# Will this change to a Trainium2 kernel pass its check?

The kernel runs 3 model parts in a row (gptneo, yuan, nllbd) on the 8 cores of one Trainium2 chip. It is written with Tile and Bass and kept as a source tree under src/, which a build step joins into one file. The check builds it, runs it in the instruction-level simulator with the race detector on, and compares the outputs with a reference. The source before the change passes.

## The change

~~~diff
--- a/src/common/arena.py
+++ b/src/common/arena.py
@@ -36,7 +36,8 @@
     )),
     (E, 8192, (*((f"turn{i}", [128, 256], F32) for i in (1, 2, 3, 4)),)),
     (E, 8192, (
-        ("p0", [128, 128, 8], BF16), ("p1", [128, 128, 8], BF16), ("pd0", [128, 8, 128], BF16), ("pd1", [128, 8, 128], BF16),
+        ("p0", [128, 128], F32), ("p1", [128, 128], F32), ("pn", [128, 256], BF16), ("pt", [128, 256], BF16),
+        ("pd", [128, 8, 256], BF16),
     )),
     (E, 8192, (("y1_all", [128, 8, 256], BF16),)),
     (E + 8192, 16384, (("spread", [128, 8, 1024], BF16),)),
@@ -53,8 +54,7 @@
         ("w_o", [128, 16, 256], BF16), ("cos", [128, 128], F32), ("sin", [128, 64], F32),
         ("ms", [128, 1], F32), ("rs", [128, 1], F32), ("q16", [128, 256], BF16), ("v16", [128, 256], BF16),
         ("s_new", [128, 2], F32), ("p_new", [128, 2], F32), ("shift", [128, 2], F32), ("sum", [128, 2], F32), ("tot", [128, 2], F32),
-        ("of8", [128, 8], F32), ("mask", [128, 128], F32), ("inv0", [128, 128], BF16), ("inv1", [128, 128], BF16),
-        ("diag0", [128, 128], BF16), ("diag1", [128, 128], BF16),
+        ("own8", [128, 8], F32), ("rsq", [128, 1], F32), ("diag0", [128, 128], BF16), ("diag1", [128, 128], BF16),
         ("mixt", [128, 256], BF16), ("mixes", [128, 8, 256], BF16), ("y1", [128, 256], BF16),
         ("gb3f", [128, 6, 8], F32), ("own3", [7, 128], BF16), ("wide3", [2, 1024], BF16), ("up3", [4, 128], BF16),
     )),
--- a/src/common/consts.py
+++ b/src/common/consts.py
@@ -11,18 +11,15 @@
     k.pool.memset(at["mhalf"][:, :], -0.5).then_inc(boot, 1)
     k.pool.memset(at["ones"][:, :], 1.0).then_inc(boot, 1)
     k.pool.wait_ge(boot, 4)
-    k.pool.tensor_copy(at["perm"][:, :].rearrange("p (j g i) -> p j g i", j=4, i=2), at["ident"][:, :].rearrange("p (g j i) -> p j g i", j=4, i=2)).then_inc(boot, 1)
-    k.pool.tensor_copy(at["unperm"][:, :].rearrange("p (g j i) -> p g j i", j=4, i=2), at["ident"][:, :].rearrange("p (j g i) -> p g j i", j=4, i=2)).then_inc(boot, 1)
+    k.pool.tensor_copy(at["perm"][:, :].rearrange("p (f g) -> p f g", f=4), at["ident"][:, :].rearrange("p (g f) -> p f g", f=4)).then_inc(boot, 1)
+    k.pool.tensor_copy(at["unperm"][:, :].rearrange("p (g f) -> p g f", f=4), at["ident"][:, :].rearrange("p (f g) -> p g f", f=4)).then_inc(boot, 1)
 def later(k):
-    at, mask = k.at, k.sem["mask"]
+    at = k.at
     k.dve.memset(at["spread"][:, :, :], 0.0).then_inc(k.sem["spread"], 1)
     k.dve.wait_ge(k.sem["boot"], BOOT)
     k.dve.tensor_reduce(
-        at["of8"][:, :], at["ident"][:, :].rearrange("q (p f) -> q f p", f=8), axis=k.x_axis, op=OP.add
-    ).then_inc(mask, 1)
-    k.dve.wait_ge(mask, 1)
-    of8 = at["of8"][:, :].rearrange("p (j i) -> p j i", i=2).unsqueeze(2).broadcast_to([128, 4, 16, 2])
-    k.dve.tensor_copy(at["mask"][:, :].rearrange("p (j g i) -> p j g i", j=4, i=2), of8).then_inc(mask, 1)
+        at["own8"][:, :], at["ident"][:, :].rearrange("q (c p) -> q c p", c=8), axis=k.x_axis, op=OP.add
+    ).then_inc(k.sem["mask"], 1)
 def causal(k, neg):
     mask = k.at["causal"]
     k.pool.memset(mask[:, :], 0.0).then_inc(k.sem["causal"], 1)
--- a/src/common/names.py
+++ b/src/common/names.py
@@ -9,7 +9,7 @@
     "sum_pe", "sum_act", "sum_dve",
     "got_parts", "got_y0t", "got_y0",
     "kt_pe", "kt_act", "kt_dve", "rms", "qkv_pe", "qkv_act", "rot_dve", "qt_pe", "spread",
-    "sc_pe", "pt_pe", "soft_dve0", "soft_act0", "soft_dve1", "soft_act1", "pv_pe", "mix_act", "w_o", "o_pe", "o_act",
+    "sc_pe", "soft_dve", "soft_act", "pv_pe", "mix_act", "w_o", "o_pe", "o_act",
     "got_mix", "got_y1",
     "small3", "pick", "causal", "mem_pe", "mem_act", "mem_dve", "ln", "ln_pe", "ln_act", "ln_dve", "proj_pe", "proj_act", "proj_dve",
     "at_pe", "at_dve", "at_act", "mix3", "merge_pe", "merge", "mlp_pe", "mlp_act", "mlp_dve", "own3", "fin_pe", "fin_dve",
--- a/src/nllbd/memory.py
+++ b/src/nllbd/memory.py
@@ -6,15 +6,14 @@
     for i in range(config.MEM_LOADS, config.MEM_LOADS + 5):
         k.pe.wait_ge(sem[f"ring{i % RING}"], LOAD * (i // RING + 1))
     k.pe.wait_ge(sem["pick"], 1)
-    k.pe.wait_ge(sem["soft_act0"], 2)
-    k.pe.wait_ge(sem["soft_act1"], 2)
-    k.pe.wait_ge(sem["soft_dve0"], 8)
+    k.pe.wait_ge(sem["kt_act"], 16)
+    k.pe.wait_ge(sem["kt_dve"], 16)
     for a in range(3):
         if a == 2:
             k.pe.wait_ge(sem["mem_act"], 1)
-        pe.transposes(k, a % 2, [at["mem"][:, a, t::8] for t in range(8)]).then_inc(sem["mem_pe"], 1)
+        pe.transposes(k, 4 + a % 2, [at["mem"][:, a, t::8] for t in range(8)]).then_inc(sem["mem_pe"], 1)
         out = at["memt"][:, :, a * 128 : a * 128 + 128]
-        tile = k.bank16(a % 2).rearrange("p (t n) -> p t n", t=8)
+        tile = k.bank16(4 + a % 2).rearrange("p (t n) -> p t n", t=8)
         if a % 2:
             k.dve.wait_ge(sem["mem_pe"], a + 1)
             k.dve.tensor_copy(out, tile).then_inc(sem["mem_dve"], 1)
@@ -24,7 +23,7 @@
     k.pe.wait_ge(sem["mem_act"], 2)
     k.pe.wait_ge(sem["mem_dve"], 1)
     everything = slice(0, 128)
-    keys = k.bank[4][:, 0:384]
+    keys = k.bank[6][:, 0:384]
     pe.chain(k, keys, [(at["w_ck"][:, t, :], at["memt"][:, t, :]) for t in range(8)], stop=False, skip_group_check=True)
     for a in range(3):
         row = bias.along_partitions(k, at["own3"], 4, everything)
@@ -33,10 +32,10 @@
     for a in range(3):
         pairs = [(at["memt"][:, t, a * 128 : a * 128 + 128], at["w_cv"][:, t, :]) for t in range(8)]
         pairs.append(bias.along_columns(k, at["own3"], 5, everything))
-        mm = pe.chain(k, k.bank[5][:, a * 128 : a * 128 + 128], pairs)
+        mm = pe.chain(k, k.bank[7][:, a * 128 : a * 128 + 128], pairs)
     mm.then_inc(sem["mem_pe"], 1)
     k.act.wait_ge(sem["mem_pe"], 4)
     k.act.activation(at["kct"][:, :], keys, ACT.Copy).then_inc(sem["mem_act"], 1)
     k.dve.wait_ge(sem["mem_pe"], 5)
-    k.dve.tensor_copy(at["vc"][:, :], k.bank[5][:, 0:384]).then_inc(sem["mem_dve"], 1)
+    k.dve.tensor_copy(at["vc"][:, :], k.bank[7][:, 0:384]).then_inc(sem["mem_dve"], 1)
 
--- a/src/schedule.py
+++ b/src/schedule.py
@@ -10,9 +10,8 @@
 from src.yuan import load as yuan_load
 def store(k):
     flat = [k.at[f"y{i}_all"][:, :, :].rearrange("p a c -> p (a c)") for i in range(3)]
-    rows = k.outs[0][:, :].rearrange("(g j i) c -> j g i c", j=4, i=2)
-    for j in range(4):
-        k.act.dma_start(rows[j, :, :, :], flat[0][32 * j : 32 * j + 32, :])
+    for f in range(4):
+        k.act.dma_start(k.outs[0][f::4, :], flat[0][32 * f : 32 * f + 32, :])
     k.sp.dma_start(k.outs[2][:, :], flat[2])
     k.sp.dma_start(k.outs[1][:, :], flat[1])
 def gptneo_layer(k):
@@ -42,12 +41,9 @@
             keys.emit(k, n)
         if n >= 2:
             scores.emit(k, n - 2)
-        if n == 20:
-            soft.emit(k, 0)
-    soft.emit(k, 1)
+    soft.emit(k)
     memory.emit(k)
-    for h in range(2):
-        values.emit(k, h)
+    values.emit(k)
     output.emit(k)
 def nllbd_layer(k):
     at, sem = k.at, k.sem
--- a/src/yuan/keys.py
+++ b/src/yuan/keys.py
@@ -2,13 +2,14 @@
 from src.common.names import ACT, LOAD, RING
 from src.yuan import config
 def emit(k, n):
-    at, sem, i = k.at, k.sem, config.KEY_LOADS + n
+    at, sem, i, bank = k.at, k.sem, config.KEY_LOADS + n, 4 + n % 4
     k.pe.wait_ge(sem[f"ring{i % RING}"], LOAD * (i // RING + 1))
-    k.pe.wait_ge(sem["kt_dve" if n % 2 else "kt_act"], n // 2)
+    if n >= 4:
+        k.pe.wait_ge(sem["kt_dve" if n % 2 else "kt_act"], n // 2 - 1)
     tiles = [at["kv"][:, n, r * 128 : r * 128 + 128] for r in range(8)]
-    pe.transposes(k, 6 + n % 2, tiles).then_inc(sem["kt_pe"], 1)
-    out = at["kt"][:, n, :].rearrange("p (f r c) -> p f r c", f=8, r=8)
-    tile = k.bank16(6 + n % 2).rearrange("p (r c f) -> p f r c", f=8, r=8)
+    pe.transposes(k, bank, tiles).then_inc(sem["kt_pe"], 1)
+    out = at["kt"][:, n, :].rearrange("p (c r s) -> p c r s", c=8, r=8)
+    tile = k.bank16(bank).rearrange("p (r c s) -> p c r s", c=8, r=8)
     if n % 2:
         k.dve.wait_ge(sem["kt_pe"], n + 1)
         k.dve.tensor_copy(out, tile).then_inc(sem["kt_dve"], 1)
--- a/src/yuan/load.py
+++ b/src/yuan/load.py
@@ -1,6 +1,5 @@
-def block(past, n):
-    head = past[:, n // 16, :, :].rearrange("(g f) (p r) e -> g p f (r e)", f=8, r=8)
-    return head[n % 16, :, :, :]
+def blocks(past):
+    return past[:, :, :, :].rearrange("(g f) h (p r) e -> g (f h p) (r e)", f=4, r=8)
 def projections(k):
     out = []
     for c, n in enumerate("qkv"):
@@ -8,11 +7,11 @@
         out += [(k.at["w_qkv"][:, c, r : r + 2, :], src[:, r : r + 2, :], None) for r in (0, 2, 4, 6)]
     return out
 def keys(k):
-    past = k.ins["yuan_k_past"][:, :, :, :]
-    return [(k.at["kv"][:, n, :], block(past, n), None if n else ("got_y0t", 16)) for n in range(32)]
+    past = blocks(k.ins["yuan_k_past"])
+    return [(k.at["kv"][:, n, :], past[n, :, :], None if n else ("got_y0t", 16)) for n in range(32)]
 def values(k):
-    past = k.ins["yuan_v_past"][:, :, :, :]
-    return [(k.at["kv"][:, n, :], block(past, n), ("kt_pe", n + 1)) for n in range(32)]
+    past = blocks(k.ins["yuan_v_past"])
+    return [(k.at["kv"][:, n, :], past[n, :, :], ("kt_pe", n + 1)) for n in range(32)]
 def small(k):
     cos, sin = k.ins["yuan_cos"][0:1, :], k.ins["yuan_sin"][0:1, :]
     return [(k.at["turns"][:, 64 * i : 64 * i + 64], src) for i, src in enumerate((cos, cos, sin))]
--- a/src/yuan/output.py
+++ b/src/yuan/output.py
@@ -2,11 +2,11 @@
 from src.common.names import ACT
 def emit(k):
     at, sem = k.at, k.sem
-    k.pool.wait_ge(sem["mix_act"], 2)
+    k.pool.wait_ge(sem["mix_act"], 1)
     exchange.gather(k, at["mixes"][:, :, :], at["mixt"][:, :], "got_mix")
     k.pe.wait_ge(sem["w_o"], 16 * 4)
     k.pe.wait_ge(sem["qkv_act"], 1)
-    acc = k.bank[0][:, 0:256]
+    acc = k.bank[3][:, 0:256]
     k.pe.matmul(acc, at["unperm"][:, :], at["y0"][:, :], start=True, stop=False)
     k.pe.wait_ge(sem["got_mix"], exchange.ALL)
     for t in range(16):
--- a/src/yuan/project.py
+++ b/src/yuan/project.py
@@ -11,6 +11,8 @@
     ).then_inc(sem["rms"], 1)
     k.pool.wait_ge(sem["rms"], 2)
     k.pool.tensor_tensor(at["rs"][:, :], at["ms"][:, :], at["mhalf"][:, :], OP.pow).then_inc(sem["rms"], 1)
+    k.dve.wait_ge(sem["rms"], 3)
+    k.dve.tensor_scalar(at["rsq"][:, :], at["rs"][:, :], config.SCALE, None, op0=OP.mult).then_inc(sem["rms"], 1)
     k.pe.wait_ge(sem["got_y0t"], exchange.ALL)
     for t in range(16):
         xt = at["msgs0"][:, t // 2, t % 2 * 64 : t % 2 * 64 + 64].bitcast(BF16)
--- a/src/yuan/rotate.py
+++ b/src/yuan/rotate.py
@@ -1,11 +1,10 @@
 from src.common.names import OP
 SPREAD, SCORE = 9, 13
-def products(k, bank, t1, t2):
+def products(k, bank, rs, t1, t2):
     at, d = k.at, k.sem["rot_dve"]
     x = bank[:, 0:256].rearrange("p (h t e) -> p h t e", h=2, t=2)
     cos = at["cos"][:, :].unsqueeze(1).broadcast_to([128, 2, 128])
     sin = at["sin"][:, :].unsqueeze(1).broadcast_to([128, 2, 64])
-    rs = at["rs"][:, 0:1]
     k.dve.scalar_tensor_tensor(t1, bank[:, 0:256].rearrange("p (h e) -> p h e", h=2), rs, cos, OP.mult, OP.mult).then_inc(d, 1)
     k.dve.scalar_tensor_tensor(t2[:, :, 0, :], x[:, :, 1, :], rs, sin, OP.mult, OP.mult).then_inc(d, 1)
     k.dve.scalar_tensor_tensor(t2[:, :, 1, :], x[:, :, 0, :], rs, sin, OP.mult, OP.mult).then_inc(d, 1)
@@ -17,9 +16,9 @@
     at, sem, d = k.at, k.sem, k.sem["rot_dve"]
     split = lambda name: at[name][:, :].rearrange("p (h t e) -> p h t e", h=2, t=2)
     k.dve.wait_ge(sem["vec_dve"], 3)
-    k.dve.wait_ge(sem["rms"], 3)
+    k.dve.wait_ge(sem["rms"], 4)
     k.dve.wait_ge(sem["qkv_pe"], 1)
-    products(k, k.bank[3], at["turn1"][:, :].rearrange("p (h e) -> p h e", h=2), split("turn2"))
+    products(k, k.bank[3], at["rsq"][:, 0:1], at["turn1"][:, :].rearrange("p (h e) -> p h e", h=2), split("turn2"))
     k.dve.wait_ge(d, 3)
     halves(k, split("q16"), split("turn1"), split("turn2"))
     k.pe.wait_ge(d, 5)
@@ -28,7 +27,7 @@
             k.bank16(2)[:, h * 128 : h * 128 + 128], at["q16"][:, h * 128 : h * 128 + 128], at["ident"][:, :]
         ).then_inc(sem["qt_pe"], 1)
     k.dve.wait_ge(sem["qkv_pe"], 2)
-    products(k, k.bank[4], at["turn3"][:, :].rearrange("p (h e) -> p h e", h=2), split("turn4"))
+    products(k, k.bank[4], at["rs"][:, 0:1], at["turn3"][:, :].rearrange("p (h e) -> p h e", h=2), split("turn4"))
     k.dve.wait_ge(sem["qt_pe"], 2)
     k.dve.wait_ge(sem["spread"], 1)
     k.dve.tensor_copy(at["spread"][:, :, 0::33], k.bank16(2)[:, 0:256].rearrange("p (w m) -> p w m", m=32)).then_inc(d, 1)
--- a/src/yuan/scores.py
+++ b/src/yuan/scores.py
@@ -1,17 +1,17 @@
 from src.yuan import rotate
 def emit(k, n):
-    at, sem, h, g = k.at, k.sem, n // 16, n % 16
+    at, sem = k.at, k.sem
     if n == 0:
         k.pe.wait_ge(sem["rot_dve"], rotate.SPREAD)
     k.pe.wait_ge(sem["kt_dve" if n % 2 else "kt_act"], n // 2 + 1)
-    for m in (2 * g, 2 * g + 1):
-        for j in range(4):
-            f = 2 * j + m % 2
+    for h in range(2):
+        for f in range(4):
+            c = 2 * f + h
             mm = k.pe.matmul(
-                k.bank[h][32 * j : 32 * j + 32, 0:128],
-                at["spread"][:, 4 * h + j, m * 32 : m * 32 + 32], at["kt"][:, n, f * 128 : f * 128 + 128],
-                start=m == 0, stop=m == 31, tile_position=(0, 32 * j),
+                k.bank[h][32 * f : 32 * f + 32, 0:128],
+                at["spread"][:, 4 * h + f, n * 32 : n * 32 + 32], at["kt"][:, n, c * 128 : c * 128 + 128],
+                start=n == 0, stop=n == 31, tile_position=(0, 32 * f),
             )
-    if g == 15:
-        mm.then_inc(sem["sc_pe"], 1)
+        if n == 31:
+            mm.then_inc(sem["sc_pe"], 1)
 
--- a/src/yuan/soft.py
+++ b/src/yuan/soft.py
@@ -1,44 +1,39 @@
 from src.common import softmax
 from src.common.names import ACT, OP
-from src.yuan import config, rotate
-def emit(k, h):
-    at, sem, d, a = k.at, k.sem, k.sem[f"soft_dve{h}"], k.sem[f"soft_act{h}"]
-    new, shift, tot = at["s_new"][:, h : h + 1], at["shift"][:, h : h + 1], at["tot"][:, h : h + 1]
-    p8, scale = at[f"p{h}"], config.SCALE
-    scores = k.bank[h][:, 0:128]
-    k.dve.wait_ge(sem["sc_pe"], h + 1)
+from src.yuan import rotate
+EXPANDED, DIAGONAL = 17, 19
+def emit(k):
+    at, sem, d, a = k.at, k.sem, k.sem["soft_dve"], k.sem["soft_act"]
+    col = lambda name, h: at[name][:, h : h + 1]
+    scores = [k.bank[h][:, 0:128] for h in range(2)]
     k.dve.wait_ge(sem["rot_dve"], rotate.SCORE)
-    k.dve.reduce_max(shift, scores, axis=k.x_axis).then_inc(d, 1)
-    k.dve.wait_ge(d, 1)
-    k.dve.tensor_scalar(shift, shift, new, -scale, op0=OP.max, op1=OP.mult).then_inc(d, 1)
-    k.act.wait_ge(d, 2)
-    softmax.exp(k, p8[:, :, :], scores.unsqueeze(2).broadcast_to([128, 128, 8]), shift, scale, at["sum"][:, h : h + 1], a)
-    k.act.activation(at["p_new"][:, h : h + 1], new, ACT.Exp, bias=shift, scale=scale).then_inc(a, 1)
-    k.dve.wait_ge(a, 2)
-    k.dve.tensor_scalar(
-        tot, at["sum"][:, h : h + 1], 0.125, at["p_new"][:, h : h + 1], op0=OP.mult, op1=OP.add
-    ).then_inc(d, 1)
-    k.dve.wait_ge(d, 3)
-    k.dve.reciprocal(tot, tot).then_inc(d, 1)
-    k.dve.wait_ge(d, 4)
-    k.dve.tensor_scalar(at[f"inv{h}"][:, :], at["ident"][:, :], tot, None, op0=OP.mult).then_inc(d, 1)
-    k.dve.tensor_scalar(
-        at[f"diag{h}"][:, :], at["unperm"][:, :], at["p_new"][:, h : h + 1], tot,
-        op0=OP.mult, op1=OP.mult,
-    ).then_inc(d, 1)
-    k.pe.wait_ge(d, 5)
-    for r in range(8):
-        mm = k.pe.matmul(
-            k.bank[4 + 2 * h + r // 4][:, r % 4 * 128 : r % 4 * 128 + 128],
-            p8[:, r * 16 : r * 16 + 16, :].rearrange("p a b -> p (a b)"), at[f"inv{h}"][:, :],
-        )
-        if r % 4 == 3:
-            mm.then_inc(sem["pt_pe"], 1)
-    k.dve.wait_ge(sem["mask"], 2)
-    for half in range(2):
-        k.dve.wait_ge(sem["pt_pe"], 2 * h + half + 1)
-        k.dve.tensor_tensor(
-            at[f"pd{h}"][:, 4 * half : 4 * half + 4, :], k.bank[4 + 2 * h + half][:, :].rearrange("p (r c) -> p r c", r=4),
-            at["mask"][:, :].unsqueeze(1).broadcast_to([128, 4, 128]), OP.mult,
+    for h in range(2):
+        k.dve.wait_ge(sem["sc_pe"], h + 1)
+        k.dve.reduce_max(col("shift", h), scores[h], axis=k.x_axis).then_inc(d, 1)
+    for h in range(2):
+        k.dve.wait_ge(d, h + 1)
+        k.dve.tensor_scalar(col("shift", h), col("shift", h), col("s_new", h), -1.0, op0=OP.max, op1=OP.mult).then_inc(d, 1)
+    for h in range(2):
+        k.act.wait_ge(d, h + 3)
+        softmax.exp(k, at[f"p{h}"][:, :], scores[h], col("shift", h), 1.0, col("sum", h), a)
+        k.act.activation(col("p_new", h), col("s_new", h), ACT.Exp, bias=col("shift", h)).then_inc(a, 1)
+    k.dve.wait_ge(a, 4)
+    k.dve.tensor_tensor(at["tot"][:, :], at["sum"][:, :], at["p_new"][:, :], OP.add).then_inc(d, 1)
+    k.dve.wait_ge(d, 5)
+    k.dve.reciprocal(at["tot"][:, :], at["tot"][:, :]).then_inc(d, 1)
+    k.dve.wait_ge(d, 6)
+    for h in range(2):
+        out = at["pn"][:, :].rearrange("p (r h s) -> p h r s", r=8, h=2)[:, h, :, :]
+        k.dve.tensor_scalar(
+            out, at[f"p{h}"][:, :].rearrange("p (r s) -> p r s", r=8), col("tot", h), None, op0=OP.mult
+        ).then_inc(d, 1)
+    k.dve.wait_ge(d, 8)
+    k.dve.transpose(at["pt"][:, :], at["pn"][:, :]).then_inc(d, 1)
+    k.dve.wait_ge(d, 9)
+    for c in range(8):
+        k.dve.tensor_scalar(at["pd"][:, c, :], at["pt"][:, :], at["own8"][:, c : c + 1], None, op0=OP.mult).then_inc(d, 1)
+    for h in range(2):
+        k.dve.tensor_scalar(
+            at[f"diag{h}"][:, :], at["unperm"][:, :], col("p_new", h), col("tot", h), op0=OP.mult, op1=OP.mult
         ).then_inc(d, 1)
 
--- a/src/yuan/values.py
+++ b/src/yuan/values.py
@@ -1,26 +1,26 @@
 from src.common.names import ACT, LOAD, RING
-from src.yuan import config
-def emit(k, h):
+from src.yuan import config, soft
+def emit(k):
     at, sem = k.at, k.sem
-    bank = k.bank[2 + h]
-    k.pe.wait_ge(sem["qkv_act"], 1)
-    k.pe.wait_ge(sem[f"soft_dve{h}"], 6)
-    k.pe.matmul(
-        bank[:, 0:128], at["v16"][:, h * 128 : h * 128 + 128], at[f"diag{h}"][:, :], start=True, stop=False,
-        skip_group_check=True,
-    )
-    k.pe.wait_ge(sem[f"soft_dve{h}"], 8)
-    for g in range(16):
-        i = config.VALUE_LOADS + 16 * h + g
+    mix = k.bank[2][:, 0:256].rearrange("p (h g f) -> p g f h", h=2, f=4)
+    k.pe.wait_ge(sem["soft_dve"], soft.EXPANDED)
+    for g in range(32):
+        i = config.VALUE_LOADS + g
         k.pe.wait_ge(sem[f"ring{i % RING}"], LOAD * (i // RING + 1))
         for r in range(8):
-            weights = at[f"pd{h}"][:, r, :].rearrange("p (j g i) -> p j g i", j=4, i=2)
-            mm = k.pe.matmul(
-                bank[:, 8 * g : 8 * g + 8].rearrange("p (j i) -> p j i", i=2),
-                at["kv"][:, 16 * h + g, r * 128 : r * 128 + 128], weights[:, :, g, :],
-                start=False, stop=g == 15 and r == 7, skip_group_check=True,
+            weights = at["pd"][:, :, r * 32 + g].rearrange("p (f h) -> p f h", h=2)
+            k.pe.matmul(
+                mix[:, g, :, :], at["kv"][:, g, r * 128 : r * 128 + 128], weights,
+                start=g == 0 and r == 0, stop=False, skip_group_check=True,
             )
+    k.pe.wait_ge(sem["qkv_act"], 1)
+    k.pe.wait_ge(sem["soft_dve"], soft.DIAGONAL)
+    for h in range(2):
+        mm = k.pe.matmul(
+            k.bank[2][:, h * 128 : h * 128 + 128], at["v16"][:, h * 128 : h * 128 + 128], at[f"diag{h}"][:, :],
+            start=False, stop=h == 1, skip_group_check=True,
+        )
     mm.then_inc(sem["pv_pe"], 1)
-    k.act.wait_ge(sem["pv_pe"], h + 1)
-    k.act.activation(at["mixt"][:, h * 128 : h * 128 + 128], bank[:, 0:128], ACT.Copy).then_inc(sem["mix_act"], 1)
+    k.act.wait_ge(sem["pv_pe"], 1)
+    k.act.activation(at["mixt"][:, :], k.bank[2][:, 0:256], ACT.Copy).then_inc(sem["mix_act"], 1)
 
~~~

## Review

In src/schedule.py the diff replaces the two soft.emit calls, one of them inside the key loop, by one call after the loop, and the two values.emit calls by one; it also changes the banks used by keys, memory, values and output. This look reads around that hunk: in what order are the emitters called, and what stands between the projection, the rotation, the keys and the scores?

~~~text
$ cat -n src/schedule.py | sed -n '1,75p'
1	from src.common import bias, consts, exchange, stream
2	from src.gptneo import down, finish, load, norm, up
3	from src.nllbd import attend, memory, merge, mlp, project as nllbd_project
4	from src.nllbd import config as nllbd
5	from src.nllbd import finish as nllbd_finish
6	from src.nllbd import load as nllbd_load
7	from src.nllbd import norm as nllbd_norm
8	from src.nllbd import vectors as nllbd_vectors
9	from src.yuan import keys, output, project, rotate, scores, soft, values, vectors
10	from src.yuan import load as yuan_load
11	def store(k):
12	    flat = [k.at[f"y{i}_all"][:, :, :].rearrange("p a c -> p (a c)") for i in range(3)]
13	    rows = k.outs[0][:, :].rearrange("(g j i) c -> j g i c", j=4, i=2)
14	    for j in range(4):
15	        k.act.dma_start(rows[j, :, :, :], flat[0][32 * j : 32 * j + 32, :])
16	    k.sp.dma_start(k.outs[2][:, :], flat[2])
17	    k.sp.dma_start(k.outs[1][:, :], flat[1])
18	def gptneo_layer(k):
19	    stream.batch(k, "rows", load.rows(k), k.act)
20	    stream.batch(k, "small", load.small(k), k.act)
21	    loads = load.up(k) + yuan_load.projections(k) + load.down(k) + yuan_load.keys(k) + nllbd_load.memory(k)
22	    stream.feed(k, 0, loads + yuan_load.values(k) + nllbd_load.loads(k))
23	    consts.make(k)
24	    norm.emit(k)
25	    stream.batch(k, "cos", yuan_load.small(k), k.pool)
26	    stream.batch(k, "small3", nllbd_load.small(k), k.pool)
27	    consts.later(k)
28	    up.emit(k)
29	    down.emit(k)
30	    vectors.emit(k)
31	    nllbd_vectors.emit(k)
32	    finish.emit(k)
33	def yuan_layer(k):
34	    project.emit(k)
35	    rotate.emit(k)
36	    bias.make(k)
37	    consts.causal(k, nllbd.NEG)
38	    stream.batch(k, "w_o", yuan_load.w_o(k), k.pool)
39	    exchange.gather(k, k.at["y0_all"][:, :, :], k.at["y0"][:, :], "got_y0")
40	    for n in range(34):
41	        if n < 32:
42	            keys.emit(k, n)
43	        if n >= 2:
44	            scores.emit(k, n - 2)
45	        if n == 20:
46	            soft.emit(k, 0)
47	    soft.emit(k, 1)
48	    memory.emit(k)
49	    for h in range(2):
50	        values.emit(k, h)
51	    output.emit(k)
52	def nllbd_layer(k):
53	    at, sem = k.at, k.sem
54	    x = at["y1_all"][:, 0:4, :].rearrange("p a c -> p (a c)")
55	    k.dve.wait_ge(sem["got_y1"], exchange.ALL)
56	    k.pe.wait_ge(sem["got_y1"], exchange.ALL)
57	    k.pe.wait_ge(sem["causal"], 2)
58	    nllbd_norm.emit(k, 0, x)
59	    nllbd_project.own(k)
60	    k.pe.wait_ge(sem["proj_act"], 1)
61	    k.pe.wait_ge(sem["proj_dve"], 1)
62	    attend.emit(k, 0, at["qkt"][:, 0:128], at["qkt"][:, 128:256], [at["v3"]], at["mixt3"][:, :], at["mixes3"][:, :, :], "got_mix3")
63	    merge.emit(k, 0, at["mixes3"], "got_mix3", x, at["x2"])
64	    nllbd_norm.emit(k, 1, at["x2"])
65	    nllbd_project.cross(k)
66	    k.pe.wait_ge(sem["proj_act"], 2)
67	    vc = [at["vc"][:, j * 128 : j * 128 + 128] for j in range(3)]
68	    attend.emit(k, 1, at["qct"][:, :], at["kct"][:, :], vc, at["mixtc"][:, :], at["mixesc"][:, :, :], "got_mixc")
69	    merge.emit(k, 1, at["mixesc"], "got_mixc", at["x2"], at["x3"])
70	    nllbd_finish.own_columns(k)
71	    nllbd_norm.emit(k, 2, at["x3"])
72	    mlp.up(k)
73	    mlp.down(k)
74	    nllbd_finish.emit(k)
75	def run(k):
~~~

With the change, the emitters run in the order project, rotate, keys with scores two behind, soft, memory, values, output. Hazards: keys.emit now writes banks 4 to 7, while rotate reads bank 4. Line 34 leads to src/yuan/project.py: which banks does the projection fill, and who reads them?

~~~text
$ cat -n src/yuan/project.py | sed -n '1,45p'
1	from src.common import exchange
2	from src.common.names import ACT, BF16, LOAD, OP, RING
3	from src.yuan import config
4	def emit(k):
5	    at, sem = k.at, k.sem
6	    k.dve.wait_ge(sem["got_y0t"], exchange.ALL)
7	    k.dve.tensor_reduce(at["ms"][:, :], at["msgs0"][:, :, 128], axis=k.x_axis, op=OP.add).then_inc(sem["rms"], 1)
8	    k.dve.wait_ge(sem["rms"], 1)
9	    k.dve.tensor_scalar(
10	        at["ms"][:, :], at["ms"][:, :], 1.0 / config.WIDTH, config.EPS, op0=OP.mult, op1=OP.add
11	    ).then_inc(sem["rms"], 1)
12	    k.pool.wait_ge(sem["rms"], 2)
13	    k.pool.tensor_tensor(at["rs"][:, :], at["ms"][:, :], at["mhalf"][:, :], OP.pow).then_inc(sem["rms"], 1)
14	    k.pe.wait_ge(sem["got_y0t"], exchange.ALL)
15	    for t in range(16):
16	        xt = at["msgs0"][:, t // 2, t % 2 * 64 : t % 2 * 64 + 64].bitcast(BF16)
17	        for c in range(3):
18	            i = config.W_LOADS + 4 * c + t // 4
19	            if t % 4 == 0:
20	                k.pe.wait_ge(sem[f"ring{i % RING}"], LOAD * (i // RING + 1))
21	            w = at["w_qkv"][:, c, t // 2, t % 2 * 256 : t % 2 * 256 + 256]
22	            mm = k.pe.matmul(k.bank[3 + c][:, 0:256], xt, w, start=t == 0, stop=t == 15)
23	            if t == 15:
24	                mm.then_inc(sem["qkv_pe"], 1)
25	    k.act.wait_ge(sem["rms"], 3)
26	    k.act.wait_ge(sem["qkv_pe"], 3)
27	    k.act.activation(at["v16"][:, :], k.bank[5][:, 0:256], ACT.Copy, scale=at["rs"][:, :]).then_inc(sem["qkv_act"], 1)
~~~

Line 22 puts q, k and v in banks 3, 4 and 5; line 27 has ACT read bank 5. The changed keys.emit lets blocks 0 and 1 write banks 4 and 5 after a ring wait alone. Following project.emit, this look reads src/yuan/rotate.py: when does DVE read bank 4, and what does PE wait for in that file?

~~~text
$ cat -n src/yuan/rotate.py | sed -n '1,60p'
1	from src.common.names import OP
2	SPREAD, SCORE = 9, 13
3	def products(k, bank, t1, t2):
4	    at, d = k.at, k.sem["rot_dve"]
5	    x = bank[:, 0:256].rearrange("p (h t e) -> p h t e", h=2, t=2)
6	    cos = at["cos"][:, :].unsqueeze(1).broadcast_to([128, 2, 128])
7	    sin = at["sin"][:, :].unsqueeze(1).broadcast_to([128, 2, 64])
8	    rs = at["rs"][:, 0:1]
9	    k.dve.scalar_tensor_tensor(t1, bank[:, 0:256].rearrange("p (h e) -> p h e", h=2), rs, cos, OP.mult, OP.mult).then_inc(d, 1)
10	    k.dve.scalar_tensor_tensor(t2[:, :, 0, :], x[:, :, 1, :], rs, sin, OP.mult, OP.mult).then_inc(d, 1)
11	    k.dve.scalar_tensor_tensor(t2[:, :, 1, :], x[:, :, 0, :], rs, sin, OP.mult, OP.mult).then_inc(d, 1)
12	def halves(k, out, t1, t2):
13	    d = k.sem["rot_dve"]
14	    k.dve.tensor_tensor(out[:, :, 0, :], t1[:, :, 0, :], t2[:, :, 0, :], OP.subtract).then_inc(d, 1)
15	    k.dve.tensor_tensor(out[:, :, 1, :], t1[:, :, 1, :], t2[:, :, 1, :], OP.add).then_inc(d, 1)
16	def emit(k):
17	    at, sem, d = k.at, k.sem, k.sem["rot_dve"]
18	    split = lambda name: at[name][:, :].rearrange("p (h t e) -> p h t e", h=2, t=2)
19	    k.dve.wait_ge(sem["vec_dve"], 3)
20	    k.dve.wait_ge(sem["rms"], 3)
21	    k.dve.wait_ge(sem["qkv_pe"], 1)
22	    products(k, k.bank[3], at["turn1"][:, :].rearrange("p (h e) -> p h e", h=2), split("turn2"))
23	    k.dve.wait_ge(d, 3)
24	    halves(k, split("q16"), split("turn1"), split("turn2"))
25	    k.pe.wait_ge(d, 5)
26	    for h in range(2):
27	        k.pe.transpose(
28	            k.bank16(2)[:, h * 128 : h * 128 + 128], at["q16"][:, h * 128 : h * 128 + 128], at["ident"][:, :]
29	        ).then_inc(sem["qt_pe"], 1)
30	    k.dve.wait_ge(sem["qkv_pe"], 2)
31	    products(k, k.bank[4], at["turn3"][:, :].rearrange("p (h e) -> p h e", h=2), split("turn4"))
32	    k.dve.wait_ge(sem["qt_pe"], 2)
33	    k.dve.wait_ge(sem["spread"], 1)
34	    k.dve.tensor_copy(at["spread"][:, :, 0::33], k.bank16(2)[:, 0:256].rearrange("p (w m) -> p w m", m=32)).then_inc(d, 1)
35	    k.dve.wait_ge(d, 8)
36	    halves(k, split("turn1"), split("turn3"), split("turn4"))
37	    k.dve.wait_ge(d, 11)
38	    k.dve.tensor_tensor(at["turn2"][:, :], at["q16"][:, :], at["turn1"][:, :], OP.mult).then_inc(d, 1)
39	    k.dve.wait_ge(d, 12)
40	    k.dve.tensor_reduce(
41	        at["s_new"][:, :], at["turn2"][:, :].rearrange("p (h e) -> p h e", h=2), axis=k.x_axis, op=OP.add
42	    ).then_inc(d, 1)
~~~

Lines 30 to 34 show DVE reading bank 4 to steps 6 to 8 of rot_dve, while PE at line 25 waits for 5 only. Does any further PE wait or other pe-prefixed statement lie between that point and the keys, in bias.make, consts.causal, stream.batch or exchange.gather?

~~~text
$ grep -rnE 'k\.pe\.(wait_ge|matmul|transpose|dma|nop)|def (make|causal|batch|gather|transposes|feed|chain|bank16)|bank16 =|bank =' src/common
src/common/bias.py:1:def make(k):
src/common/kit.py:10:        self.bank = [tc.nc.alloc_psum_tensor(f"bank{i}", [128, 512], names.F32) for i in range(8)]
src/common/kit.py:12:    def bank16(self, i):
src/common/stream.py:3:def feed(k, first, loads):
src/common/stream.py:10:def batch(k, sem, loads, engine):
src/common/consts.py:3:def make(k):
src/common/consts.py:26:def causal(k, neg):
src/common/vectors.py:3:    return k.pe.matmul(out, row[:, i::step], k.at["ident"][0:n, 0:n])
src/common/vectors.py:5:    return k.pe.matmul(out, k.at["ones"][:, :], row)
src/common/exchange.py:3:def gather(k, out, src, sem):
src/common/pe.py:1:def chain(k, out, pairs, start=True, stop=True, **how):
src/common/pe.py:3:        mm = k.pe.matmul(out, lhst, rhs, start=start and n == 0, stop=stop and n == len(pairs) - 1, **how)
src/common/pe.py:5:def transposes(k, bank, tiles, first=0):
src/common/pe.py:7:        mm = k.pe.transpose(k.bank16(bank)[:, n * 128 : n * 128 + 128], tile, k.at["ident"][:, :])
~~~

No k.pe.wait_ge stands in src/common; pe.transposes, at src/common/pe.py line 5, carries none. The ring wait in keys.emit remains as a possible guard of banks 4 and 5. Following stream.feed from schedule line 22: what does a load wait for before it is issued, and can that imply rotation?

~~~text
$ cat -n src/common/stream.py | sed -n '1,30p'
1	from src.common.names import LOAD, RING
2	AHEAD = 6
3	def feed(k, first, loads):
4	    for i, (dst, src, gate) in enumerate(loads, first):
5	        if gate:
6	            k.sp.wait_ge(k.sem[gate[0]], gate[1])
7	        if i >= AHEAD:
8	            k.sp.wait_ge(k.sem[f"ring{(i - AHEAD) % RING}"], LOAD * ((i - AHEAD) // RING + 1))
9	        k.sp.dma_start(dst, src).then_inc(k.sem[f"ring{i % RING}"], LOAD)
10	def batch(k, sem, loads, engine):
11	    for dst, src in loads:
12	        engine.dma_start(dst, src).then_inc(k.sem[sem], 16)
~~~

The diff makes keys blocks 0 and 1 write banks 4 and 5 while rot_dve and qkv_act mark the end of the reads of those banks. Where in src does anything wait on rot_dve or qkv_act, and where are the counts of the other changed semaphores waited on?

~~~text
$ grep -rnE 'rot_dve|qkv_act|soft_act|soft_dve|"rms"|"mask"|"pt_pe"|kt_act|kt_dve|KEY_LOADS|VALUE_LOADS|W_LOADS|MEM_LOADS|RING =' src
src/nllbd/config.py:5:MEM_LOADS = END_KEYS
src/nllbd/memory.py:6:    for i in range(config.MEM_LOADS, config.MEM_LOADS + 5):
src/nllbd/memory.py:9:    k.pe.wait_ge(sem["soft_act0"], 2)
src/nllbd/memory.py:10:    k.pe.wait_ge(sem["soft_act1"], 2)
src/nllbd/memory.py:11:    k.pe.wait_ge(sem["soft_dve0"], 8)
src/common/arena.py:56:        ("of8", [128, 8], F32), ("mask", [128, 128], F32), ("inv0", [128, 128], BF16), ("inv1", [128, 128], BF16),
src/common/names.py:7:    "boot", "mask", "rows", "small", "cos", "vec_pe", "vec_dve", "sent",
src/common/names.py:11:    "kt_pe", "kt_act", "kt_dve", "rms", "qkv_pe", "qkv_act", "rot_dve", "qt_pe", "spread",
src/common/names.py:12:    "sc_pe", "pt_pe", "soft_dve0", "soft_act0", "soft_dve1", "soft_act1", "pv_pe", "mix_act", "w_o", "o_pe", "o_act",
src/common/consts.py:17:    at, mask = k.at, k.sem["mask"]
src/common/consts.py:25:    k.dve.tensor_copy(at["mask"][:, :].rearrange("p (j g i) -> p j g i", j=4, i=2), of8).then_inc(mask, 1)
src/yuan/soft.py:5:    at, sem, d, a = k.at, k.sem, k.sem[f"soft_dve{h}"], k.sem[f"soft_act{h}"]
src/yuan/soft.py:10:    k.dve.wait_ge(sem["rot_dve"], rotate.SCORE)
src/yuan/soft.py:36:            mm.then_inc(sem["pt_pe"], 1)
src/yuan/soft.py:37:    k.dve.wait_ge(sem["mask"], 2)
src/yuan/soft.py:39:        k.dve.wait_ge(sem["pt_pe"], 2 * h + half + 1)
src/yuan/soft.py:42:            at["mask"][:, :].unsqueeze(1).broadcast_to([128, 4, 128]), OP.mult,
src/yuan/config.py:5:W_LOADS = END_UP
src/yuan/config.py:6:KEY_LOADS = FIRST
src/yuan/config.py:7:END_KEYS = KEY_LOADS + 32
src/yuan/config.py:8:VALUE_LOADS = END_KEYS + 5
src/yuan/config.py:9:END_LOADS = VALUE_LOADS + 32
src/yuan/output.py:8:    k.pe.wait_ge(sem["qkv_act"], 1)
src/yuan/values.py:6:    k.pe.wait_ge(sem["qkv_act"], 1)
src/yuan/values.py:7:    k.pe.wait_ge(sem[f"soft_dve{h}"], 6)
src/yuan/values.py:12:    k.pe.wait_ge(sem[f"soft_dve{h}"], 8)
src/yuan/values.py:14:        i = config.VALUE_LOADS + 16 * h + g
src/yuan/project.py:7:    k.dve.tensor_reduce(at["ms"][:, :], at["msgs0"][:, :, 128], axis=k.x_axis, op=OP.add).then_inc(sem["rms"], 1)
src/yuan/project.py:8:    k.dve.wait_ge(sem["rms"], 1)
src/yuan/project.py:11:    ).then_inc(sem["rms"], 1)
src/yuan/project.py:12:    k.pool.wait_ge(sem["rms"], 2)
src/yuan/project.py:13:    k.pool.tensor_tensor(at["rs"][:, :], at["ms"][:, :], at["mhalf"][:, :], OP.pow).then_inc(sem["rms"], 1)
src/yuan/project.py:18:            i = config.W_LOADS + 4 * c + t // 4
src/yuan/project.py:25:    k.act.wait_ge(sem["rms"], 3)
src/yuan/project.py:27:    k.act.activation(at["v16"][:, :], k.bank[5][:, 0:256], ACT.Copy, scale=at["rs"][:, :]).then_inc(sem["qkv_act"], 1)
src/yuan/scores.py:5:        k.pe.wait_ge(sem["rot_dve"], rotate.SPREAD)
src/yuan/scores.py:6:    k.pe.wait_ge(sem["kt_dve" if n % 2 else "kt_act"], n // 2 + 1)
src/yuan/rotate.py:4:    at, d = k.at, k.sem["rot_dve"]
src/yuan/rotate.py:13:    d = k.sem["rot_dve"]
src/yuan/rotate.py:17:    at, sem, d = k.at, k.sem, k.sem["rot_dve"]
(45 lines in all)
~~~

The ring wait does not imply rotation: stream.py lines 5 to 9 show load gates and earlier loads only. The lookup showed scores.py line 5 waiting on rot_dve, after three key blocks have been emitted; five of 45 lines stayed unprinted. Where are pv_pe and mix_act, which now reach 1, and the load gates waited on?

~~~text
$ grep -rnE 'pv_pe|mix_act|sc_pe|qkv_pe|kt_pe|got_y0t|soft_|"of8"|"inv|\("mask|"p0"|"pd|SCALE' src
src/gptneo/finish.py:33:    exchange.gather(k, at["msgs0"][:, :, :], at["msg0"][:, :], "got_y0t")
src/nllbd/config.py:4:EPS, SCALE, NEG = 1e-05, 0.125, -1e30
src/nllbd/memory.py:9:    k.pe.wait_ge(sem["soft_act0"], 2)
src/nllbd/memory.py:10:    k.pe.wait_ge(sem["soft_act1"], 2)
src/nllbd/memory.py:11:    k.pe.wait_ge(sem["soft_dve0"], 8)
src/nllbd/attend.py:21:        k.dve.tensor_scalar(shift, shift, -config.SCALE, None, op0=OP.mult).then_inc(d, 1)
src/nllbd/attend.py:23:        softmax.exp(k, at["p3"][:, h, 0:keys], scores, shift, config.SCALE, tot, a)
src/nllbd/load.py:15:    out = [(k.at["mem"][:, a, :], mem[:, a, :], ("qkv_pe", 3)) for a in range(3)]
src/nllbd/load.py:18:    out = [(k.at["w_att"][:, i, :, :], tiles(k, n), ("sc_pe", 2)) for i, n in enumerate(("w_q", "w_k", "w_v", "w_cq"))]
src/common/bias.py:2:    k.pool.wait_ge(k.sem["qkv_pe"], 3)
src/common/arena.py:39:        ("p0", [128, 128, 8], BF16), ("p1", [128, 128, 8], BF16), ("pd0", [128, 8, 128], BF16), ("pd1", [128, 8, 128], BF16),
src/common/arena.py:56:        ("of8", [128, 8], F32), ("mask", [128, 128], F32), ("inv0", [128, 128], BF16), ("inv1", [128, 128], BF16),
src/common/names.py:10:    "got_parts", "got_y0t", "got_y0",
src/common/names.py:11:    "kt_pe", "kt_act", "kt_dve", "rms", "qkv_pe", "qkv_act", "rot_dve", "qt_pe", "spread",
src/common/names.py:12:    "sc_pe", "pt_pe", "soft_dve0", "soft_act0", "soft_dve1", "soft_act1", "pv_pe", "mix_act", "w_o", "o_pe", "o_act",
src/common/consts.py:21:        at["of8"][:, :], at["ident"][:, :].rearrange("q (p f) -> q f p", f=8), axis=k.x_axis, op=OP.add
src/common/consts.py:24:    of8 = at["of8"][:, :].rearrange("p (j i) -> p j i", i=2).unsqueeze(2).broadcast_to([128, 4, 16, 2])
src/yuan/soft.py:5:    at, sem, d, a = k.at, k.sem, k.sem[f"soft_dve{h}"], k.sem[f"soft_act{h}"]
src/yuan/soft.py:7:    p8, scale = at[f"p{h}"], config.SCALE
src/yuan/soft.py:9:    k.dve.wait_ge(sem["sc_pe"], h + 1)
src/yuan/soft.py:24:    k.dve.tensor_scalar(at[f"inv{h}"][:, :], at["ident"][:, :], tot, None, op0=OP.mult).then_inc(d, 1)
src/yuan/soft.py:33:            p8[:, r * 16 : r * 16 + 16, :].rearrange("p a b -> p (a b)"), at[f"inv{h}"][:, :],
src/yuan/soft.py:41:            at[f"pd{h}"][:, 4 * half : 4 * half + 4, :], k.bank[4 + 2 * h + half][:, :].rearrange("p (r c) -> p r c", r=4),
src/yuan/config.py:4:EPS, SCALE = 1e-06, 0.088388348
src/yuan/output.py:5:    k.pool.wait_ge(sem["mix_act"], 2)
src/yuan/values.py:7:    k.pe.wait_ge(sem[f"soft_dve{h}"], 6)
src/yuan/values.py:12:    k.pe.wait_ge(sem[f"soft_dve{h}"], 8)
src/yuan/values.py:17:            weights = at[f"pd{h}"][:, r, :].rearrange("p (j g i) -> p j g i", j=4, i=2)
src/yuan/values.py:23:    mm.then_inc(sem["pv_pe"], 1)
src/yuan/values.py:24:    k.act.wait_ge(sem["pv_pe"], h + 1)
src/yuan/values.py:25:    k.act.activation(at["mixt"][:, h * 128 : h * 128 + 128], bank[:, 0:128], ACT.Copy).then_inc(sem["mix_act"], 1)
src/yuan/project.py:6:    k.dve.wait_ge(sem["got_y0t"], exchange.ALL)
src/yuan/project.py:14:    k.pe.wait_ge(sem["got_y0t"], exchange.ALL)
src/yuan/project.py:24:                mm.then_inc(sem["qkv_pe"], 1)
src/yuan/project.py:26:    k.act.wait_ge(sem["qkv_pe"], 3)
src/yuan/scores.py:16:        mm.then_inc(sem["sc_pe"], 1)
src/yuan/rotate.py:21:    k.dve.wait_ge(sem["qkv_pe"], 1)
src/yuan/rotate.py:30:    k.dve.wait_ge(sem["qkv_pe"], 2)
src/yuan/load.py:12:    return [(k.at["kv"][:, n, :], block(past, n), None if n else ("got_y0t", 16)) for n in range(32)]
src/yuan/load.py:15:    return [(k.at["kv"][:, n, :], block(past, n), ("kt_pe", n + 1)) for n in range(32)]
(43 lines in all)
~~~

The second lookup showed that pv_pe and mix_act are waited on in values.py and output.py, which the diff adjusts, and load gates use sc_pe 2 and qkv_pe 3, still reached. Following kit.py line 10: are banks raw memory with plain engine handles, or tiles?

~~~text
$ cat -n src/common/kit.py | sed -n '1,45p'
1	from concourse import mybir
2	from src.common import arena, names
3	class Kit:
4	    def __init__(self, tc, ins, outs):
5	        self.tc, self.nc, self.ins, self.outs = tc, tc.nc, ins, outs
6	        self.pe, self.act, self.dve = tc.nc.tensor, tc.nc.scalar, tc.nc.vector
7	        self.pool, self.sp = tc.nc.gpsimd, tc.nc.sync
8	        self.x_axis = mybir.AxisListType.X
9	        self.sem = {n: tc.alloc_semaphore(n, fresh=True) for n in names.SEMAPHORES}
10	        self.bank = [tc.nc.alloc_psum_tensor(f"bank{i}", [128, 512], names.F32) for i in range(8)]
11	        self.at = {n: arena.place(tc.nc, n, *spot) for n, spot in arena.spots().items()}
12	    def bank16(self, i):
13	        return self.bank[i][:, :].bitcast(names.BF16)
~~~

This look asks where lib/concourse names the race detector, so as to see whether PSUM accesses of PE, DVE and ACT are included and what orders them.

~~~text
$ grep -rnE '[Rr]ace.?[Dd]etect|vector.?clock|happens.?before|data race|semaphore race' lib/concourse
(library or docs, not printed)
~~~

kit.py line 10 allocates banks as PSUM tensors, with no tile. The race detector lookup pointed to lib/concourse/race_detector.pyi, line 112 on. Does that stub show that engine accesses need a semaphore order, and does it leave PSUM out?

~~~text
$ cat -n lib/concourse/race_detector.pyi | sed -n '100,178p'
(library or docs, not printed)
~~~

bias.make is called in schedule.py line 36 between rotate and keys and waits on qkv_pe: does any statement of src/common/bias.py hold PE back until the reads of banks 4 and 5 are done?

~~~text
$ cat -n src/common/bias.py | sed -n '1,40p'
1	def make(k):
2	    k.pool.wait_ge(k.sem["qkv_pe"], 3)
3	    k.pool.tensor_copy(
4	        k.at["pick"][:, :, :], k.at["ident"][0:8, 0:8].unsqueeze(2).broadcast_to([8, 8, 128])
5	    ).then_inc(k.sem["pick"], 1)
6	def along_columns(k, rows, i, cols):
7	    n = rows.shape[0]
8	    return k.at["pick"][0:n, i, :], rows[:, cols]
9	def along_partitions(k, rows, i, cols):
10	    n = rows.shape[0]
11	    return rows[:, cols], k.at["pick"][0:n, i, :]
~~~

The changed soft.emit uses k.dve.transpose from [128, 256] to [128, 256], which a build could refuse before any race shows: does lib/concourse/bass.py define the vector transpose, and with what checks on shape?

~~~text
$ grep -rnE 'def transpose\(|32x32|DVE transpose|transpose.*(assert|must be)' lib/concourse/bass.py
(nothing)
~~~

The stub lines name a RaceDetector but did not show its order rule or PSUM coverage. bias.make has only a Pool wait and holds no PE back before the keys. The grep in bass.py printed no transpose check, so that refusal hazard stays open. No PE wait before keys 0 and 1 covers the reads of banks 4 and 5. Does the check report that overlap as a data race?

## Verdict

1. The change spreads key blocks over banks 4 to 7 (bank 4 + n % 4), and waits for an eviction from n = 4 on. Before, keys used banks 6 and 7.
2. project.py line 22 puts k in bank 4 and v in bank 5. DVE reads bank 4 in rotate.py line 31 (rot_dve steps 6 to 8). ACT reads bank 5 in project.py line 27 (qkv_act).
3. Before keys 0, PE waits for rot_dve 5 only (rotate.py line 25). DVE issues the bank 4 reads after that step. PE then passes two transposes and reaches keys 0 and 1.
4. Candidate guards fail: scores.py line 5 waits for rot_dve 9 only after keys 2 has been emitted (schedule.py lines 40 to 44); the qkv_act waits stand in values and output; the ring waits follow load gates (stream.py lines 5 to 9, got_y0t 16 for key 0); bias.make waits on Pool.
5. Thus PE writes bank 4 against the DVE reads and bank 5 against the ACT read, unordered. This weighs most, and likely fires.
6. Closed: load gates sc_pe 2 and qkv_pe 3 are still reached, and pv_pe and mix_act waits are adjusted to 1.
7. Open: checks of k.dve.transpose at build, the order of own8 reads without a mask wait, arena neighbours, numerical layout. These weigh less.

Forecast: data race.

## The check

~~~text
tile_stack_gptneo_yuan_nllbd.py: 39 modules, 1022 lines
E   concourse.bass_interp.WorkerRaceCondition: Worker process crashed during simulation: 1 (exit code 1), 2 (exit code 1), 3 (exit code 1), 4 (exit code 1), 5 (exit code 1), 6 (exit code 1), 7 (exit code 1), 8 (exit code 1)
E   Worker 1 raised bass_rust.PsumBankConflict: PSUM bank conflict (core 0): DVE READ(bank4) and the earlier PE WRITE(bank4) both use PSUM bank 4, partitions 0-31, and nothing orders them: the earlier instruction is PE instruction #261 and engine DVE is only synchronized with PE instructions through #255. Two engines may not access one 2048-byte PSUM bank within the same 32-partition quadrant at the same time, reads included and whether or not their bytes overlap (here partitions 0-127 on PE and 0-127 on DVE): the bank is one single-ported RAM per partition and the hardware does not arbitrate. On trn2 the NEFF runs to completion and NRT reports TRAINIUM_NC_ERROR_TYPE_PSUM_COLLISION (NRT_EXEC_COMPLETED_WITH_ERR, code 1004), a colliding read can return corrupted data and a colliding Activation or DVE write is mostly dropped; measured for every pairing of a PE write, an Activation read or write and a DVE read or write in one block, clean across quadrants and across banks. Order the two with a semaphore wait, or put them on different banks. (neuron-cc's scheduler fences such pairs, in a 
E   Prior Instruction I-1046 :  PE Matmult out=[dt.bfloat16@bank4_set+256:[[1024, 128], [1, 128]]] in=[dt.bfloat16@timed_kernel/ident_156_set:[[128, 128], [1, 128]], dt.bfloat16@timed_kernel/kv_104_set+256:[[32768, 128], [1, 128]]] start_tensor_calc=True stop_tensor_calc=True is_transpose=True tile_size=(128, 128) tile_position=(0, 0)  layer=timed_kernel
E   Current Instruction I-1017 : DVE TensorScalarPtr wait:S[qkv_pe]>=2 out=[dt.float32@timed_kernel/turn3_143_set:[[256, 128], [1, 256]]] in=[dt.float32@bank4_set:[[512, 128], [1, 256]], dt.float32@timed_kernel/rs_179_set:[[1, 128], [1, 1]], dt.float32@timed_kernel/cos_176_set:[[128, 128], [0, 2], [1, 128]]] op0=AluOpType.mult reverse0=False op1=AluOpType.mult reverse1=False apply_transpose=False is_tensor_scalar_addr=False is_scalar_tensor_tensor=True is_tensor_tensor_scan=False negate_second_output=False  update:S[rot_dve]++1 layer=timed_kernel
E   Prior WRITE AP: PhysicalAccessPattern(ap=[[1024, 128], [1, 128]], offset=256, dtype=dt.bfloat16, dynamic_ap_info=None, memref='bank4', memsetref='bank4_set', shape_register=None, bass_ap=None)
E   Current READ AP: PhysicalAccessPattern(ap=[[512, 128], [1, 256]], offset=0, dtype=dt.float32, dynamic_ap_info=None, memref='bank4', memsetref='bank4_set', shape_register=None, bass_ap=None)
E   Prior Instruction Traceback:
E     File "test_sim_stack_gptneo_yuan_nllbd.py", line 1161, in test_tile_stack_gptneo_yuan_nllbd
E       _rtest()
E     File "test_sim_stack_gptneo_yuan_nllbd.py", line 867, in test_tile_stack_gptneo_yuan_nllbd
E       _ret = tile_stack_gptneo_yuan_nllbd_kernel(tc, ins, outs)
E     File "src/main.py:13, in tile_stack_gptneo_yuan_nllbd_kernel
E       schedule__run(k)
E     File "src/schedule.py:74, in schedule__run
E       schedule__yuan_layer(k)
E     File "src/schedule.py:41, in schedule__yuan_layer
E       yuan_keys__emit(k, n)
E     File "src/yuan/keys.py:10, in yuan_keys__emit
E       common_pe__transposes(k, bank, tiles).then_inc(sem["kt_pe"], 1)
E     File "src/common/pe.py:7, in common_pe__transposes
E       mm = k.pe.transpose(k.bank16(bank)[:, n * 128 : n * 128 + 128], tile, k.at["ident"][:, :])
E   Current Instruction Traceback:
E     File "test_sim_stack_gptneo_yuan_nllbd.py", line 1161, in test_tile_stack_gptneo_yuan_nllbd
E       _rtest()
E     File "test_sim_stack_gptneo_yuan_nllbd.py", line 867, in test_tile_stack_gptneo_yuan_nllbd
E       _ret = tile_stack_gptneo_yuan_nllbd_kernel(tc, ins, outs)
E     File "src/main.py:13, in tile_stack_gptneo_yuan_nllbd_kernel
E       schedule__run(k)
E     File "src/schedule.py:74, in schedule__run
E       schedule__yuan_layer(k)
E     File "src/schedule.py:34, in schedule__yuan_layer
E       yuan_rotate__emit(k)
E     File "src/yuan/rotate.py:30, in yuan_rotate__emit
E       yuan_rotate__products(k, k.bank[4], at["rs"][:, 0:1], at["turn3"][:, :].rearrange("p (h e) -> p h e", h=2), split("turn4"))
E     File "src/yuan/rotate.py:8, in yuan_rotate__products
E       k.dve.scalar_tensor_tensor(t1, bank[:, 0:256].rearrange("p (h e) -> p h e", h=2), rs, cos, common_names__OP.mult, common_names__OP.mult).then_inc(d, 1)
E   (The other workers' errors are in this exception's `raised`, and on stderr.)
1 failed
~~~

## Finding the cause

The check answered the overlap question: PsumBankConflict on bank 4, DVE reading after PE instruction #261, with DVE synchronized only through #255. The traceback names keys.py line 10. This look reads the changed src/yuan/keys.py: which lines stand before that transposes statement, and where can a wait go?

~~~text
$ cat -n src/yuan/keys.py | sed -n '1,20p'
1	from src.common import pe
2	from src.common.names import ACT, LOAD, RING
3	from src.yuan import config
4	def emit(k, n):
5	    at, sem, i, bank = k.at, k.sem, config.KEY_LOADS + n, 4 + n % 4
6	    k.pe.wait_ge(sem[f"ring{i % RING}"], LOAD * (i // RING + 1))
7	    if n >= 4:
8	        k.pe.wait_ge(sem["kt_dve" if n % 2 else "kt_act"], n // 2 - 1)
9	    tiles = [at["kv"][:, n, r * 128 : r * 128 + 128] for r in range(8)]
10	    pe.transposes(k, bank, tiles).then_inc(sem["kt_pe"], 1)
11	    out = at["kt"][:, n, :].rearrange("p (c r s) -> p c r s", c=8, r=8)
12	    tile = k.bank16(bank).rearrange("p (r c s) -> p c r s", c=8, r=8)
13	    if n % 2:
14	        k.dve.wait_ge(sem["kt_pe"], n + 1)
15	        k.dve.tensor_copy(out, tile).then_inc(sem["kt_dve"], 1)
16	    else:
17	        k.act.wait_ge(sem["kt_pe"], n + 1)
18	        k.act.activation(out, tile, ACT.Copy).then_inc(sem["kt_act"], 1)
~~~

The traceback also names rotate.py line 30, which moved by one line in the change: after the change, which rot_dve count marks the last read of bank 4, and does anything in it wait for PE keys?

~~~text
$ cat -n src/yuan/rotate.py | sed -n '1,42p'
1	from src.common.names import OP
2	SPREAD, SCORE = 9, 13
3	def products(k, bank, rs, t1, t2):
4	    at, d = k.at, k.sem["rot_dve"]
5	    x = bank[:, 0:256].rearrange("p (h t e) -> p h t e", h=2, t=2)
6	    cos = at["cos"][:, :].unsqueeze(1).broadcast_to([128, 2, 128])
7	    sin = at["sin"][:, :].unsqueeze(1).broadcast_to([128, 2, 64])
8	    k.dve.scalar_tensor_tensor(t1, bank[:, 0:256].rearrange("p (h e) -> p h e", h=2), rs, cos, OP.mult, OP.mult).then_inc(d, 1)
9	    k.dve.scalar_tensor_tensor(t2[:, :, 0, :], x[:, :, 1, :], rs, sin, OP.mult, OP.mult).then_inc(d, 1)
10	    k.dve.scalar_tensor_tensor(t2[:, :, 1, :], x[:, :, 0, :], rs, sin, OP.mult, OP.mult).then_inc(d, 1)
11	def halves(k, out, t1, t2):
12	    d = k.sem["rot_dve"]
13	    k.dve.tensor_tensor(out[:, :, 0, :], t1[:, :, 0, :], t2[:, :, 0, :], OP.subtract).then_inc(d, 1)
14	    k.dve.tensor_tensor(out[:, :, 1, :], t1[:, :, 1, :], t2[:, :, 1, :], OP.add).then_inc(d, 1)
15	def emit(k):
16	    at, sem, d = k.at, k.sem, k.sem["rot_dve"]
17	    split = lambda name: at[name][:, :].rearrange("p (h t e) -> p h t e", h=2, t=2)
18	    k.dve.wait_ge(sem["vec_dve"], 3)
19	    k.dve.wait_ge(sem["rms"], 4)
20	    k.dve.wait_ge(sem["qkv_pe"], 1)
21	    products(k, k.bank[3], at["rsq"][:, 0:1], at["turn1"][:, :].rearrange("p (h e) -> p h e", h=2), split("turn2"))
22	    k.dve.wait_ge(d, 3)
23	    halves(k, split("q16"), split("turn1"), split("turn2"))
24	    k.pe.wait_ge(d, 5)
25	    for h in range(2):
26	        k.pe.transpose(
27	            k.bank16(2)[:, h * 128 : h * 128 + 128], at["q16"][:, h * 128 : h * 128 + 128], at["ident"][:, :]
28	        ).then_inc(sem["qt_pe"], 1)
29	    k.dve.wait_ge(sem["qkv_pe"], 2)
30	    products(k, k.bank[4], at["rs"][:, 0:1], at["turn3"][:, :].rearrange("p (h e) -> p h e", h=2), split("turn4"))
31	    k.dve.wait_ge(sem["qt_pe"], 2)
32	    k.dve.wait_ge(sem["spread"], 1)
33	    k.dve.tensor_copy(at["spread"][:, :, 0::33], k.bank16(2)[:, 0:256].rearrange("p (w m) -> p w m", m=32)).then_inc(d, 1)
34	    k.dve.wait_ge(d, 8)
35	    halves(k, split("turn1"), split("turn3"), split("turn4"))
36	    k.dve.wait_ge(d, 11)
37	    k.dve.tensor_tensor(at["turn2"][:, :], at["q16"][:, :], at["turn1"][:, :], OP.mult).then_inc(d, 1)
38	    k.dve.wait_ge(d, 12)
39	    k.dve.tensor_reduce(
40	        at["s_new"][:, :], at["turn2"][:, :].rearrange("p (h e) -> p h e", h=2), axis=k.x_axis, op=OP.add
41	    ).then_inc(d, 1)
~~~

The check stopped at the first conflict, so this look asks which banks the emitters of src name.

~~~text
$ grep -rnE 'bank(16)?[[(]|bank =|transposes\(' src
src/gptneo/down.py:13:                k.bank[n][:, :], at["hidt"][:, j, :], at["w_down"][:, j, n * 512 : n * 512 + 512],
src/gptneo/down.py:22:            k.act.activation(out, k.bank[n][:, :], ACT.Copy).then_inc(sem["down_act"], 1)
src/gptneo/down.py:25:            k.dve.tensor_copy(out, k.bank[n][:, :]).then_inc(sem["down_dve"], 1)
src/gptneo/norm.py:13:    k.pe.transpose(k.bank16(4)[:, 0:32], at["gb_rows"][:, :], at["ident"][0:32, 0:32]).then_inc(sem["n1_pe"], 1)
src/gptneo/norm.py:15:    k.dve.tensor_copy(at["gb"][:, :], k.bank16(4)[:, 0:32]).then_inc(sem["n1_dve"], 1)
src/gptneo/norm.py:20:            k.bank16(t // 4)[:, t % 4 * 128 : t % 4 * 128 + 128], at["h"][:, t * 128 : t * 128 + 128], at["ident"][:, :]
src/gptneo/norm.py:30:            out, tile = at["ht"][:, t, :], k.bank16(q)[:, t % 4 * 128 : t % 4 * 128 + 128]
src/gptneo/up.py:15:                k.bank[4 + j // 4][:, j % 4 * 128 : j % 4 * 128 + 128],
src/gptneo/up.py:22:            k.bank[4 + j // 4][:, j % 4 * 128 : j % 4 * 128 + 128],
src/gptneo/up.py:31:            at["hidt"][:, 4 * half : 4 * half + 4, :], k.bank[4 + half][:, :].rearrange("p (j n) -> p j n", j=4),
src/gptneo/finish.py:5:    acc = k.bank[4][:, 0:256]
src/gptneo/finish.py:22:            k.bank16(5)[:, i * 128 : i * 128 + 128], at["y0"][:, i::2], at["ident"][:, :]
src/gptneo/finish.py:28:            at["msg0"][:, i * 64 : i * 64 + 64].bitcast(BF16), k.bank16(5)[:, i * 128 : i * 128 + 128],
src/nllbd/norm.py:13:        pe.transposes(k, 6 + half, tiles).then_inc(sem["ln_pe"], 1)
src/nllbd/norm.py:19:        out, tile = at["ht3"][:, t, :], k.bank16(6 + t // 4)[:, t % 4 * 128 : t % 4 * 128 + 128]
src/nllbd/mlp.py:12:                k.bank[0][:, j * 128 : j * 128 + 128], at["w_up3"][:, t, j * 128 : j * 128 + 128], at["ht3"][:, t, :],
src/nllbd/mlp.py:17:            k, k.bank[0][:, j * 128 : j * 128 + 128], [bias.along_partitions(k, at["up3"], j, slice(0, 128))],
src/nllbd/mlp.py:22:    k.act.activation(at["hidt3"][:, :], k.bank[0][:, :], ACT.Relu).then_inc(sem["mlp_act"], 1)
src/nllbd/mlp.py:28:        pe.chain(k, k.bank[2 + n][:, :], pairs).then_inc(sem["mlp_pe"], 1)
src/nllbd/mlp.py:31:    k.act.activation(part[:, 0:512], k.bank[2][:, :], ACT.Copy).then_inc(sem["mlp_act"], 1)
src/nllbd/mlp.py:33:    k.dve.tensor_copy(part[:, 512:1024], k.bank[3][:, :]).then_inc(sem["mlp_dve"], 1)
src/nllbd/project.py:7:    out = k.bank[0][:, place * 128 : place * 128 + 128]
src/nllbd/project.py:20:    pe.chain(k, k.bank[1][:, 0:128], pairs).then_inc(sem["proj_pe"], 1)
src/nllbd/project.py:22:    k.act.activation(at["qkt"][:, :], k.bank[0][:, 0:256], ACT.Copy).then_inc(sem["proj_act"], 1)
src/nllbd/project.py:24:    k.dve.tensor_copy(at["v3"][:, :], k.bank[1][:, 0:128]).then_inc(sem["proj_dve"], 1)
src/nllbd/project.py:28:    k.act.activation(k.at["qct"][:, :], k.bank[0][:, 0:128], ACT.Copy).then_inc(k.sem["proj_act"], 1)
src/nllbd/merge.py:10:        pe.chain(k, k.bank[4 + n][:, :], pairs, stop=False)
src/nllbd/merge.py:17:            mm = pe.chain(k, k.bank[4 + n][:, :], [pair], start=False, stop=t == 7)
src/nllbd/merge.py:24:            k.act.activation(out[:, cols], k.bank[4][:, :], ACT.Copy).then_inc(sem["merge"], 1)
src/nllbd/merge.py:27:            k.dve.tensor_copy(out[:, cols], k.bank[5][:, :]).then_inc(sem["merge"], 1)
src/nllbd/merge.py:30:            k.dve.tensor_tensor(out[:, cols], k.bank[4 + n][:, :], x[:, cols], OP.add).then_inc(sem["merge"], 1)
src/nllbd/vectors.py:8:        mm = vectors.columns(k, k.bank[3][:, 6 * t : 6 * t + 6], at["gb3"], 8, t)
src/nllbd/vectors.py:12:        at["gb3f"][:, :, :], k.bank[3][:, 0:48].rearrange("p (t u) -> p u t", u=6)
src/nllbd/memory.py:14:        pe.transposes(k, 4 + a % 2, [at["mem"][:, a, t::8] for t in range(8)]).then_inc(sem["mem_pe"], 1)
src/nllbd/memory.py:16:        tile = k.bank16(4 + a % 2).rearrange("p (t n) -> p t n", t=8)
src/nllbd/memory.py:26:    keys = k.bank[6][:, 0:384]
src/nllbd/memory.py:35:        mm = pe.chain(k, k.bank[7][:, a * 128 : a * 128 + 128], pairs)
src/nllbd/memory.py:40:    k.dve.tensor_copy(at["vc"][:, :], k.bank[7][:, 0:384]).then_inc(sem["mem_dve"], 1)
src/nllbd/finish.py:11:    acc = k.bank[1][:, 0:128]
src/nllbd/attend.py:10:        mm = pe.chain(k, k.bank[2 + h][:, 0:keys], [(qt[rows, :], kt[rows, :])], stop=u == 1, tile_position=(64 * h, 0))
(73 lines in all)
~~~

keys.py line 6 holds the ring wait that precedes the transposes at line 10, and lines 7 and 8 wait only from n = 4. In rotate.py the last of three bank 4 reads raises rot_dve to 8, and none of them waits for keys. Do waits on rot_dve and qkv_act before keys 0 and 1 clear the check?

The message names a PSUM bank conflict on bank 4: PE instruction #261, the key transpose of keys.py line 10, against the DVE read at rotate.py line 30 (products, line 8). DVE is synchronized with PE only through #255. PE passes rotate.py line 24 at rot_dve 5, does two query transposes and proceeds to keys 0, with a ring wait alone. DVE makes its bank 4 reads as steps 6, 7 and 8 (three products after three products and two halves), so PE may write first. The change set this off with bank = 4 + n % 4 in keys.py line 5, and no wait for the bank's readers for n below 4. By the code bank 5 has the same gap: no wait puts the write of keys 1 after ACT's read of v in project.py (qkv_act 1).

~~~diff
--- a/src/yuan/keys.py
+++ b/src/yuan/keys.py
@@ -4,6 +4,10 @@
 def emit(k, n):
     at, sem, i, bank = k.at, k.sem, config.KEY_LOADS + n, 4 + n % 4
     k.pe.wait_ge(sem[f"ring{i % RING}"], LOAD * (i // RING + 1))
+    if n == 0:
+        k.pe.wait_ge(sem["rot_dve"], 8)
+    if n == 1:
+        k.pe.wait_ge(sem["qkv_act"], 1)
     if n >= 4:
         k.pe.wait_ge(sem["kt_dve" if n % 2 else "kt_act"], n // 2 - 1)
     tiles = [at["kv"][:, n, r * 128 : r * 128 + 128] for r in range(8)]
~~~

The bank 4 conflict should be gone, and bank 5 likely shows none. No cycle is expected, since the three bank 4 reads need qkv_pe 2 and v16 needs qkv_pe 3, all raised before the keys. The check likely passes; the read of own8 without a mask wait and the vector transpose remain less certain.

~~~text
tile_stack_gptneo_yuan_nllbd.py: 39 modules, 1026 lines
Relative error of output 0 in the simulator: 2.730e-03
Relative error of output 1 in the simulator: 3.980e-03
Relative error of output 2 in the simulator: 6.486e-03
1 passed
~~~

## Why

In the changed src/yuan/keys.py, PE transposes key block 0 into bank 4, where project.py had put k. Until then PE had waited on rot_dve only up to 5, while DVE's three reads of bank 4 in rotate.py raise it to 6, 7 and 8. The check reported a PsumBankConflict between that transpose and the first of those reads. With PE waiting for rot_dve 8 before block 0 and qkv_act 1 before block 1, it passed. Both waits were added together, so the runs do not isolate whether bank 5, which ACT reads for v16, also conflicted.

To carry away: key transposes into bank 4 without a wait for DVE's reads of k failed; kept to banks 6 and 7, or begun in bank 4 after rot_dve 8 and in bank 5 after qkv_act 1, they passed.

Read before the verdict: src/schedule.py:1-75, src/yuan/project.py:1-45, src/yuan/rotate.py:1-60, src/common/stream.py:1-30, src/common/kit.py:1-45, lib/concourse/race_detector.pyi:100-178, src/common/bias.py:1-40.
